# Will this change to a Trainium2 kernel pass its check?

The kernel runs 3 model parts in a row (starcoder3, gmlpb, pe) on the 8 cores of one Trainium2 chip. It is written with Tile and Bass and kept as a source tree under src/, which a build step joins into one file. The check builds it, runs it in the instruction-level simulator with the race detector on, and compares the outputs with a reference. The source before the change passes.

## The change

~~~diff
--- a/src/common/vectors.py
+++ b/src/common/vectors.py
@@ -17,8 +17,9 @@
         for name, source in names:
             self.at[name] = (page, self.used[page], len(blocks))
             for first, size in blocks:
-                row, at = rows[self.used[page] : self.used[page] + 1, 0:size], self.k.pid * own + first
-                dmas.append((row, self.k.ins[source][bass.ds(at, size)].unsqueeze(0)))
+                for col in range(0, 128, size):
+                    row = rows[self.used[page] : self.used[page] + 1, col : col + size]
+                    dmas.append((row, self.k.ins[source][bass.ds(self.k.pid * own + first, size)].unsqueeze(0)))
                 self.used[page] += 1
         assert self.used[page] <= 128
         return dmas
--- a/src/gmlpb/config.py
+++ b/src/gmlpb/config.py
@@ -4,4 +4,5 @@
 KT = WIDTH // P
 OWN = HALF // CORES
 BLOCKS = ((0, 128), (128, 64))
+WIDE = 256
 
--- a/src/gmlpb/features.py
+++ b/src/gmlpb/features.py
@@ -1,8 +1,7 @@
 from src.common.kern import ACT, OP
 from src.common.norm_rows import inverse_root
 from src.common.order import section
-from src.common.rows import by_tile, natural
-from src.gmlpb.config import BLOCKS, KT, OWN, P, TILES
+from src.gmlpb.config import BLOCKS, CORES, KT, OWN, P, TILES, WIDE
 def gates(k, b):
     m = k.mem
     with section(k, f"gm_gates{b}"):
@@ -27,14 +26,13 @@
 def values(k, b):
     m = k.mem
     with section(k, f"gm_values{b}"):
-        for i, (first, size) in enumerate(BLOCKS):
-            psum = k.bank(4 + i)[0:size, :]
+        for i in range(2):
+            psum = k.bank(4 + i)
             for kt in range(KT):
-                h = natural(m[f"gm_h{b}{kt // (KT // 2)}"][:, kt % (KT // 2), :, :], 0, TILES)
-                w = m[f"gm_wv{b}"][:, kt, first : first + size]
-                last = k.pe.matmul(by_tile(psum), w, h, start=kt == 0, stop=kt == KT - 1)
+                h = m[f"gm_h{b}{kt // (KT // 2)}"][:, kt % (KT // 2), :, :].rearrange("q c r -> q (c r)")
+                last = k.pe.matmul(psum, m[f"gm_wv{b}"][:, kt, P * i : P * i + P], h, start=kt == 0, stop=kt == KT - 1)
             k.ACT.wait(k.PE.mark(last))
-            out, bias = m[f"gm_u{i}"][:], k.vec(f"gm_bv{b}", i)[0:size]
+            out, bias = m[f"gm_u{i}"][:], k.vec(f"gm_bv{b}", i)
             k.over(k.ACT.mark(k.act.activation(out, psum, ACT.Gelu_apprx_tanh, bias=bias, scale=1.0)), 4 + i, f"gm_u{i}")
 def normalize(k, b):
     m, roots = k.mem, []
@@ -50,35 +48,37 @@
             for i in range(2):
                 t = 2 * half + i
                 args = mv[:, t, 0:1], mv[:, t, 1:2], OP.subtract, OP.mult
-                done = k.DVE.mark(k.dve.tensor_scalar(m[f"gm_n{half}"][:, i, :], m["gm_v"][:, t, :], *args))
+                for out, first in ((slice(0, OWN), 0), (slice(OWN, WIDE), BLOCKS[1][0])):
+                    done = k.DVE.mark(k.dve.tensor_scalar(m[f"gm_n{half}"][:, i, out], m["gm_v"][:, t, first:], *args))
             k.over(done, f"gm_n{half}")
 def mix(k, b):
     m = k.mem
     with section(k, f"gm_mix{b}"):
         for half in range(2):
-            for i, (first, size) in enumerate(BLOCKS):
-                psum = k.bank(4 + i)[0:size, :]
+            for i in range(2):
                 for j in range(2):
-                    n, w = m[f"gm_n{half}"][:, j, first : first + size], m[f"gm_wposT{b}"][:, 2 * half + j, :]
-                    last = k.pe.matmul(psum, n, w, start=half + j == 0, stop=half + j == 2)
+                    n, w = m[f"gm_n{half}"][:, j, P * i : P * i + P], m[f"gm_wposT{b}"][:, 2 * half + j, :]
+                    last = k.pe.matmul(k.bank(4 + i), n, w, start=half + j == 0, stop=half + j == 2)
                 if half:
-                    gate(k, b, i, size, psum, k.PE.mark(last))
-def gate(k, b, i, size, psum, ready):
+                    gate(k, b, i, k.PE.mark(last))
+def gate(k, b, i, ready):
     m = k.mem
     k.DVE.wait(ready)
-    z, c, gain = m[f"gm_z{i}"][:], m[f"gm_c{b}{i}"][:], k.vec(f"gm_gs{b}", i)[0:size]
-    k.over(k.DVE.mark(k.dve.scalar_tensor_tensor(z, psum, gain, c, OP.mult, OP.add)), 4 + i)
+    z, c, gain = m[f"gm_z{i}"][:], m[f"gm_c{b}{i}"][:], k.vec(f"gm_gs{b}", i)
+    k.over(k.DVE.mark(k.dve.scalar_tensor_tensor(z, k.bank(4 + i), gain, c, OP.mult, OP.add)), 4 + i)
     k.DVE.wait_own()
     k.over(k.DVE.mark(k.dve.tensor_tensor(z, z, m[f"gm_u{i}"][:], OP.mult)), f"gm_z{i}")
-def output(k, b):
+def send(k, b, meet):
+    m, pattern = k.mem, "R q (S f) -> S q R f"
+    meet.scatter(m[f"gm_zr{b}0"][:], m["gm_z0"][:], pattern)
+    half, received = BLOCKS[1][1], m[f"gm_zr{b}1"]
+    pairs = [(received[:half, 1:, :], m["gm_z1"][:half, :], None), (received[half:, :CORES, :], m["gm_z1"][half:, :], None)]
+    meet.exchanges(pairs, rearrange=pattern)
+def output(k, b, psum):
     m = k.mem
-    with section(k, f"gm_output{b}"):
-        for i in range(2):
-            for t in range(TILES):
-                z, w = m[f"gm_z{i}"][:, P * t : P * t + P], m[f"gm_wout{b}{i}"][:]
-                last = k.PE.mark(k.pe.matmul(k.bank(t), z, w, start=i == 0, stop=i == 1))
-                if i:
-                    line, copy = ((k.ACT, k.act.copy), (k.DVE, k.dve.tensor_copy))[t % 2]
-                    line.wait(last)
-                    k.over(line.mark(copy(m[f"gm_part{t}"][:], k.bank(t))), t, f"gm_part{t}")
+    pairs = [(m[f"gm_zr{b}0"][:, r, :], m[f"gm_wouta{b}"][:, r, :]) for r in range(CORES)]
+    pairs += [(m[f"gm_zr{b}1"][:, 2 * i + 1, :], m[f"gm_woutb{b}"][:, i, :]) for i in range(CORES // 2)]
+    for i, (z, w) in enumerate(pairs):
+        last = k.pe.matmul(psum, z, w, start=i == 0, stop=i == len(pairs) - 1)
+    return last
 
--- a/src/gmlpb/layer.py
+++ b/src/gmlpb/layer.py
@@ -13,11 +13,16 @@
         turn_vectors(k, 1, 5, scaled=[("pe_b_q", SCALE)])
 def weights(k):
     for b in range(2):
-        k.stream.send(loads.w_in(k, b) + loads.w_out(k, b) + [loads.positions(k, b)])
+        k.stream.send(loads.w_in(k, b) + [loads.positions(k, b)])
     k.stream.send(loads.late_biases(k))
+def late_weights(k, g):
+    (a0, b0), (a1, b1) = (loads.w_out(k, b) for b in range(2))
+    some = ([], [a0], [b0, b1], [a1])[g]
+    if some:
+        k.stream.send(some)
 def buffers(k, b):
     m = k.mem
-    return [m[f"gm_h{b}0"][:], m[f"gm_h{b}1"][:], m[f"gm_allstats{b}"][:]] + [m[f"gm_recv{b}{t}"][:] for t in range(TILES)]
+    return [m[f"gm_{name}"][:] for name in (f"h{b}0", f"h{b}1", f"allstats{b}", f"zr{b}0", f"zr{b}1")]
 def block(k, b, x, meet, late):
     m = k.mem
     rows.stats(k, b, x)
@@ -47,18 +52,16 @@
     warm(k, 2, f"mix{b}", bank=3)
     features.normalize(k, b)
     features.mix(k, b)
-    features.output(k, b)
-    pairs = [(m[f"gm_recv{b}{t}"][:], m[f"gm_part{t}"][:]) for t in range(TILES)]
-    for some in (pairs[:2], pairs[2:3], pairs[3:]):
-        meet.scatter_rows(*some)
+    features.send(k, b, meet)
     k.rest.fill(f"gm_parts{b}")
 def run(k):
     m = k.mem
     rows_ = lambda t: m["sc_y0" if t < TILES else "sc_y0_last"][16 * t : 16 * t + 16, :]
     low = Output(k, "y0_low", rows_, 512, k.outs[0][:, 0:512], range(TILES + 1))
     outs = buffers(k, 0) + buffers(k, 1) + k.rest.buffers(range(2)) + [low.all[:]]
-    with meeting(k, outs, n=len(outs) - 3) as meet:
+    with meeting(k, outs, n=len(outs) - 1, phases=2, roots=1) as meet:
         block(k, 0, lambda: m["sc_y0"][0:ROWS, :], meet, lambda: low.send(meet))
+        meet.phase_over()
         pe_layer.early_loads(k)
         rows.collect(k, 0, "gm_x")
         block(k, 1, lambda: m["gm_x"][:], meet, lambda: k.rest.send(meet, range(2)))
--- a/src/gmlpb/loads.py
+++ b/src/gmlpb/loads.py
@@ -1,5 +1,5 @@
 from concourse import bass
-from src.gmlpb.config import BLOCKS, HALF, OWN, P, ROWS
+from src.gmlpb.config import BLOCKS, HALF, OWN, P, ROWS, WIDE
 def vectors(k):
     pairs = []
     for b in range(2):
@@ -21,20 +21,22 @@
         row = k.ins[f"gmlpb_b_out{b}"][:].unsqueeze(0).to_broadcast([ROWS, 512])
         out.append((f"gm_bo{b}", [(k.mem[f"gm_bo{b}"][:], row)]))
         row = k.ins[f"gmlpb_b_pos{b}"].rearrange("p o -> o p").to_broadcast([P, 512])
-        out.append((f"gm_bp{b}", [(k.mem[f"gm_bp{b}"][:], row)]))
+        out.append((f"gm_bpos{b}", [(k.mem[f"gm_bpos{b}"][:], row)]))
     return out
 def positions(k, b):
     return f"gm_wpos{b}", [(k.mem[f"gm_wpos{b}"][:], k.ins[f"gmlpb_w_pos{b}"].rearrange("(t q) p -> q t p", q=P))]
 def w_in(k, b):
     w = k.ins[f"gmlpb_w_in{b}"].rearrange("(k p) f -> p k f", p=P)
-    loads = []
-    for name, first in (("wg", HALF), ("wv", 0)):
-        loads.append((f"gm_{name}{b}", [(k.mem[f"gm_{name}{b}"][:], w[:, :, bass.ds(k.pid * OWN + first, OWN)])]))
-    return loads
+    gates, values = k.mem[f"gm_wg{b}"], k.mem[f"gm_wv{b}"]
+    cols = lambda first, size: w[:, :, bass.ds(k.pid * OWN + first, size)]
+    first, size = BLOCKS[1]
+    twice = [(values[:, :, 0:OWN], cols(0, OWN)), (values[:, :, OWN:WIDE], cols(first, size))]
+    return [(f"gm_wg{b}", [(gates[:], cols(HALF, OWN))]), (f"gm_wv{b}", twice)]
 def w_out(k, b):
-    w = k.ins[f"gmlpb_w_out{b}"]
-    return [
-        (f"gm_wout{b}{i}", [(k.mem[f"gm_wout{b}{i}"][:], w[bass.ds(k.pid * OWN + first, size), :])])
-        for i, (first, size) in enumerate(BLOCKS)
-    ]
+    w, (first, size) = k.ins[f"gmlpb_w_out{b}"], BLOCKS[1]
+    one, two = k.mem[f"gm_wouta{b}"], k.mem[f"gm_woutb{b}"]
+    by_core = w.rearrange("(r f) n -> f r n", f=OWN)
+    by_pair = w.rearrange("(i h f) n -> h f i n", h=2, f=OWN)
+    halves = [(two[size * h : size * h + size], by_pair[h, first : first + size]) for h in range(2)]
+    return [(f"gm_wouta{b}", [(one[:], by_core[0:first])]), (f"gm_woutb{b}", halves)]
 
--- a/src/gmlpb/plan.py
+++ b/src/gmlpb/plan.py
@@ -1,5 +1,5 @@
 from src.common.kern import BF16, F32
-from src.gmlpb.config import KT, OWN, P, ROWS, TILES
+from src.gmlpb.config import CORES, KT, OWN, P, ROWS, TILES, WIDE
 from src.starcoder3.plan import RA, RB, RC, RD, SLOT
 def place(k, places):
     at, end = k.mem.place, places["end"]
@@ -7,13 +7,14 @@
         last = f"gm_{b}"
         slot, wide, small = RC + SLOT * b + 1024, RC + SLOT * (2 + b) + 1024, RC + SLOT * 4 + 1024
         at(f"gm_wg{b}", [128, KT, OWN], BF16, slot, ("sc_upA", last))
-        at(f"gm_wv{b}", [128, KT, OWN], BF16, slot + 1536, ("sc_upA", last))
-        at(f"gm_wout{b}0", [128, 512], BF16, slot + 3072, ("sc_upA", last))
-        at(f"gm_wout{b}1", [64, 512], BF16, slot + 4096, ("sc_upA", last))
+        at(f"gm_wv{b}", [128, KT, WIDE], BF16, slot + 1536, ("sc_upA", last))
+        at(f"gm_wouta{b}", [128, CORES, 512], BF16, RD + (10240, 27648)[b], ("gm_0", last))
+        at(f"gm_woutb{b}", [128, CORES // 2, 512], BF16, RD + (18432, 22528)[b], ("gm_0", last))
         at(f"gm_wposT{b}", [128, TILES, 512], BF16, wide, ("sc_upA", last))
-        at(f"gm_c{b}1", [64, 512], BF16, wide + 4096, ("sc_upA", last))
+        at(f"gm_c{b}1", [128, 512], BF16, wide + 4096, ("sc_upA", last))
         at(f"gm_c{b}0", [128, 512], BF16, small + 1024 * b, ("sc_upA", last))
         at(f"gm_wpos{b}", [128, TILES, 512], BF16, RB + SLOT * (3 + b) + 1024, ("sc_upA", "sc_upB"))
+        at(f"gm_bpos{b}", [P, 512], BF16, RB + SLOT * (3 + b) + 5120, ("sc_upA", "sc_upB"))
     for b in range(2):
         at(f"gm_bg{b}", [1, OWN], BF16, end + 1024 + 384 * b, ("start", "gm_1"))
         at(f"gm_bo{b}", [ROWS, 512], BF16, places["bias0"] + 1024 * b, ("sc_upA", "gm_1"))
@@ -22,24 +23,19 @@
     low, high = RA, RA + 12800
     for half in range(2):
         at(f"gm_h0{half}", [128, KT // 2, 8, ROWS], BF16, low + 2048 * half, ("gm_0", "gm_1"))
-        at(f"gm_h1{half}", [128, KT // 2, 8, ROWS], BF16, RD + 25600 + 2048 * half, ("gm_0", "gm_1"))
+        at(f"gm_h1{half}", [128, KT // 2, 8, ROWS], BF16, high + 7680 + 2048 * half, ("gm_0", "gm_1"))
         at(f"gm_h_own{half}", [128, KT // 2, ROWS], BF16, high + 3072 + 256 * half, ("gm_0", "gm_1"))
+        at(f"gm_n{half}", [128, 2, WIDE], BF16, low + 5632 + 1024 * half, ("gm_0", "gm_1"))
+        at(f"gm_u{half}", [128, 512], BF16, low + 7680 + 1024 * half, ("gm_0", "gm_1"))
+        at(f"gm_z{half}", [128, 512], BF16, low + 9728 + 1024 * half, ("gm_0", "gm_1"))
     at("gm_v", [128, TILES, OWN], BF16, low + 4096, ("gm_0", "gm_1"))
-    for half in range(2):
-        at(f"gm_n{half}", [128, 2, OWN], BF16, low + 5632 + 768 * half, ("gm_0", "gm_1"))
-    at("gm_u0", [128, 512], BF16, low + 7168, ("gm_0", "gm_1"))
-    at("gm_u1", [64, 512], BF16, low + 8192, ("gm_0", "gm_1"))
-    at("gm_z0", [128, 512], BF16, low + 9216, ("gm_0", "gm_1"))
-    at("gm_z1", [64, 512], BF16, low + 10240, ("gm_0", "gm_1"))
-    at("gm_stats", [128, TILES, 6], F32, low + 11264, ("gm_0", "gm_1"))
-    at("gm_allstats0", [128, 8, TILES, 6], F32, low + 11360, ("gm_0", "gm_1"))
-    at("gm_allstats1", [128, 8, TILES, 6], F32, RD + 33792, ("gm_0", "gm_1"))
+    at("gm_stats", [128, TILES, 6], F32, low + 11776, ("gm_0", "gm_1"))
+    for b in range(2):
+        at(f"gm_allstats{b}", [128, 8, TILES, 6], F32, (low + 11872, high + 3584)[b], ("gm_0", "gm_1"))
+        at(f"gm_zr{b}0", [128, CORES, ROWS], BF16, high + 4608 + 1024 * b, ("gm_0", "gm_1"))
+        at(f"gm_zr{b}1", [128, CORES + 1, ROWS], BF16, high + (11776, 13824)[b], ("gm_0", "gm_1"))
     at("gm_x", [ROWS, 512], F32, high, ("gm_0", "gm_1"))
     at("gm_rows_n", [ROWS, 512], BF16, high + 2048, ("gm_0", "gm_1"))
-    for t in range(TILES):
-        at(f"gm_part{t}", [128, 512], BF16, high + 3584 + 1024 * t, ("gm_0", "gm_1"))
-        at(f"gm_recv0{t}", [128, 512], BF16, high + 7680 + 1024 * t, ("gm_0", "gm_1"))
-        at(f"gm_recv1{t}", [128, 512], BF16, RD + 29696 + 1024 * t, ("gm_0", "gm_1"))
     at("gm_y", [ROWS, 512], BF16, high + 16384, ("gm_1", "end"))
     at("turn_temp", [128, KT * ROWS], F32, high + 17408, ("gm_0", "end"))
 
--- a/src/gmlpb/positions.py
+++ b/src/gmlpb/positions.py
@@ -1,14 +1,14 @@
 from src.common.flip import flip
 from src.common.kern import OP
 from src.common.order import Ring, section
-from src.gmlpb.config import BLOCKS, P, TILES
+from src.gmlpb.config import P, TILES
 def permute(k, b):
     m = k.mem
     with section(k, f"gm_permute{b}"):
-        for q in range(TILES):
-            out = m[f"gm_wperm{b}"][:, q, :].rearrange("q (c t p) -> q c t p", t=TILES, p=16)
-            raw = m[f"gm_wpos{b}"][:, q, :].rearrange("q (t c p) -> q c t p", t=TILES, p=16)
-            k.POOL.mark(k.pool.tensor_copy(out, raw))
+        pairs = [(m[f"gm_wperm{b}"][:, q, :], m[f"gm_wpos{b}"][:, q, :]) for q in range(TILES)]
+        for out, raw in (*pairs, (m[f"gm_bp{b}"][:], m[f"gm_bpos{b}"][:])):
+            out = out.rearrange("q (c t p) -> q c t p", t=TILES, p=16)
+            k.POOL.mark(k.pool.tensor_copy(out, raw.rearrange("q (t c p) -> q c t p", t=TILES, p=16)))
 def transpose(k, b, half):
     m = k.mem
     with section(k, f"gm_transpose{b}{half}"):
@@ -19,7 +19,8 @@
             view, turned = flip(k, bank, blocks, m["ident"][:], P)
             line, copy = lines[i]
             line.wait(turned)
-            banks.free(line.mark(copy(m[f"gm_wposT{b}"][:, :, P * q : P * q + P], view)))
+            out = m[f"gm_wposT{b}"][:].rearrange("k n (c t p) -> k n t c p", t=TILES, p=16)[:, :, q]
+            banks.free(line.mark(copy(out, view.rearrange("k n (c p) -> k n c p", p=16))))
         banks.over(k)
 def constants(k, b):
     m = k.mem
@@ -28,10 +29,9 @@
         for t in range(TILES):
             last = k.pe.matmul(sums, m["ones"][:], m[f"gm_wposT{b}"][:, t, :], start=t == 0, stop=t == TILES - 1)
         k.DVE.wait(k.PE.mark(last))
-        for i, (first, size) in enumerate(BLOCKS):
-            bias, c = k.vec(f"gm_bs{b}", i)[0:size], m[f"gm_c{b}{i}"]
-            args = sums[0:size, :], bias, m[f"gm_bp{b}"][0:size, :], OP.mult, OP.add
-            last = k.DVE.mark(k.dve.scalar_tensor_tensor(c[:], *args))
+        for i in range(2):
+            bias, c = k.vec(f"gm_bs{b}", i), m[f"gm_c{b}{i}"]
+            last = k.DVE.mark(k.dve.scalar_tensor_tensor(c[:], sums, bias, m[f"gm_bp{b}"][:], OP.mult, OP.add))
             k.over(last, f"gm_c{b}{i}")
         k.over(last, 4)
 
--- a/src/gmlpb/rows.py
+++ b/src/gmlpb/rows.py
@@ -1,10 +1,9 @@
-from src.common.collect import add_parts
 from src.common.flip import turn_rows
 from src.common.kern import OP
 from src.common.norm_rows import center_scale, row_stats
 from src.common.order import Ring, section
-from src.common.setup import idle
-from src.gmlpb.config import KT, ROWS, TILES
+from src.gmlpb import features
+from src.gmlpb.config import KT, ROWS
 def stats(k, b, x):
     with section(k, f"gm_rowstats{b}"):
         small = k.mem["small"]
@@ -26,9 +25,7 @@
 def collect(k, b, out):
     m = k.mem
     with section(k, f"gm_collect{b}"):
-        spare, received = Ring([1]), [m[f"gm_recv{b}{t}"][:] for t in range(TILES)]
-        psum, summed = add_parts(k, 0, received, ROWS, [], lambda i: i > 1 and idle(k, 1, spare))
-        spare.over(k)
-        k.DVE.wait(summed)
+        psum = k.bank(0)[0:ROWS, :]
+        k.DVE.wait(k.PE.mark(features.output(k, b, psum)))
         k.over(k.DVE.mark(k.dve.tensor_tensor(m[out][:], m["gm_x"][:], psum, OP.add)), out, 0)
 
--- a/src/schedule.py
+++ b/src/schedule.py
@@ -17,7 +17,7 @@
     with k.tc.manual_schedule():
         program(k)
 GAPS = {"low0": 1, "low1": 1, "gm_norm": 2, "gm_h": 3, "gm_stats00": 1, "gm_stats01": 1, "gm_stats1": 2}
-GAPS |= {"gm_parts0": 3, "gm_parts1": 2, "pe_norm": 2, "pe_h": 2}
+GAPS |= {"gm_parts0": 2, "gm_parts1": 2, "pe_norm": 2, "pe_h": 3}
 def program(k):
     k.rest = Rest(k, GAPS)
     setup.identity(k)
--- a/src/starcoder3/layer.py
+++ b/src/starcoder3/layer.py
@@ -110,6 +110,7 @@
             gm_positions.permute(k, b)
         for g in range(PIECES):
             up.blocks(k, B, range(g, g + 1))
+            gm_layer.late_weights(k, g)
         low_columns(k, range(B.first, TILES - 1), meet)
         gm_positions.transpose(k, 0, 0)
         k.rest.fill("low0")
--- a/src/starcoder3/plan.py
+++ b/src/starcoder3/plan.py
@@ -31,7 +31,7 @@
         at(f"sc_low_part{t}", [128, 512], BF16, RB + SLOT * t, ("sc_upB", "gm_0"))
         at(f"sc_low_recv{t}", [128, 512], BF16, RC + SLOT * t, ("sc_upA", "gm_0"))
         at(f"sc_high_part{t}", [128, 512 * (COLS - 1)], BF16, RB + SLOT * t + 1024, ("gm_0", "gm_1" if t < 2 else "pe_in"))
-        at(f"sc_high_recv{t}", [128, 512 * (COLS - 1)], BF16, RD + 5120 * t, ("gm_0", "end"))
+        at(f"sc_high_recv{t}", [128, 512 * (COLS - 1)], BF16, RD + 5120 * t, ("gm_0" if t < 2 else "pe_in", "end"))
     at("sc_affine", [128, 4, KT], F32, places["end"] + 2560, ("start", "sc_upA"))
     at("vec_rows1", [128, 128], BF16, places["end"] + 2944, ("start", "sc_upA"))
     at("sc_affine_raw", [4 * PIECES, P * PIECE], BF16, RC + 4 * SLOT + 1280, ("start", "sc_ln1"))
~~~

## Review

The diff replaces meet.scatter_rows with meet.scatter and meet.exchanges and opens the meeting in src/gmlpb/layer.py with phases=2, roots=1 and n=len(outs) - 1, then calls meet.phase_over. Where are these methods defined and which other places use them?

~~~text
$ grep -rnE 'phase_over|phases|roots|def (exchanges|exchange|scatter|scatter_rows|meeting|gather)|meeting\(|meet\.' src
src/starcoder3/down.py:16:        meet.scatter_rows(*some)
src/starcoder3/layer.py:28:    with meeting(k, outs, phases=1) as meet:
src/starcoder3/layer.py:52:    with meeting(k, outs) as meet:
src/starcoder3/layer.py:107:    with meeting(k, [m[f"sc_low_recv{t}"][:] for t in range(TILES)]) as meet:
src/starcoder3/kv.py:34:    meet.scatter(m["sc_k_raw"][:], m["sc_k_dup"][:].rearrange("q s t -> q (s t)"), "R q (S t) -> S q R t")
src/starcoder3/kv.py:35:    meet.scatter(m["sc_v"][:], own, "R t p (S f) -> S (R p) t f", source=m["sc_v_dup"][:])
src/starcoder3/attend.py:62:        meet.scatter_rows((k.mem[f"sc_recv{t}"][:], k.mem[f"sc_part{t}"][:]))
src/starcoder3/ln1.py:46:        meet.gather_turned(k.mem[f"sc_h1{chunk.name}{g}"][:], k.mem[f"sc_h1{chunk.name}_own{g}"])
src/starcoder3/residual.py:38:        meet.gather_turned(k.mem[f"sc_h2{name}{g}"][:], k.mem[f"sc_h2{name}_own{g}"])
src/pe/layer.py:17:        meet.scatter_rows((k.mem[f"pe_recv{t}{j}"][:], k.mem[f"pe_part{t}{j}"][:]))
src/pe/layer.py:18:def gather(k, meet, name):
src/pe/layer.py:20:        meet.gather_turned(k.mem[f"{name}{half}"][:], k.mem[f"{name}_own{half}"])
src/pe/layer.py:28:    roots = [one.all[:] for one in (y1, *high)] + [half[:] for half in halves]
src/pe/layer.py:29:    outs = [m[f"pe_h{i}"][:] for i in range(2)] + recv + [m[f"pe_h2{i}"][:] for i in range(2)] + roots
src/pe/layer.py:31:    with meeting(k, outs + k.rest.buffers(range(2, 5)), n=n, phases=2, roots=len(roots)) as meet:
src/pe/layer.py:66:        meet.phase_over()
src/common/root.py:8:        meet.to_root(self.all[:], pieces)
src/common/root.py:19:        meet.to_root(buffer[:], pieces)
src/common/exchange.py:6:    def __init__(self, k, cc, n, phases, roots):
src/common/exchange.py:8:        self.locals, self.root_locals = list(cc.sems[n : n + phases]), list(cc.sems[n + phases : n + phases + roots])
src/common/exchange.py:9:        self.local = self.locals.pop(0) if phases else None
src/common/exchange.py:26:    def exchange(self, out, mine, source=None, **pattern):
src/common/exchange.py:28:    def exchanges(self, triples, **pattern):
src/common/exchange.py:35:    def phase_over(self):
src/common/exchange.py:40:    def gather(self, out, mine, pattern):
src/common/exchange.py:42:    def scatter(self, out, mine, pattern, source=None):
src/common/exchange.py:44:    def gather_turned(self, all_, own):
src/common/exchange.py:46:    def scatter_rows(self, *pairs):
src/common/exchange.py:49:def meeting(k, outs, stream=None, n=None, phases=0, roots=0):
src/common/exchange.py:51:    with k.tc.collective(replica_groups=EVERYONE, shared_outs=outs, sems=n + phases + roots, stream=stream) as cc:
src/common/exchange.py:52:        one = Meeting(k, cc, n, phases, roots)
src/common/exchange.py:55:        one.phase_over()
src/gmlpb/layer.py:27:        meet.gather(m[f"gm_h{b}{half}"][:], m[f"gm_h_own{half}"][:], "R q b t -> S q b R t")
src/gmlpb/layer.py:33:    meet.gather(all_.rearrange("p c t s -> p c (t s)"), stats, "R p f -> S p R f")
src/gmlpb/layer.py:53:        meet.scatter_rows(*some)
src/gmlpb/layer.py:60:    with meeting(k, outs, n=len(outs) - 3) as meet:
src/gmlpb/features.py:40:    m, roots = k.mem, []
src/gmlpb/features.py:47:            roots.append(inverse_root(k, mv[:, tiles.start : tiles.stop, 1]))
src/gmlpb/features.py:49:            k.DVE.wait(roots[half])
~~~

The grep showed methods of Meeting and the function meeting in src/common/exchange.py, on lines 6 to 55, with phases=2 and roots used before in src/pe/layer.py line 31. How are semaphores allotted to phases and roots, who waits on them, and what order does phase_over give?

~~~text
$ cat -n src/common/exchange.py | sed -n '1,70p'
1	from contextlib import contextmanager
2	from concourse import bass, mybir
3	from concourse.libnrt import PhysicalAddress, get_dma_mask_from_physical, logical_to_physical_core_id
4	from src.common.kern import CORES, EVERYONE
5	class Meeting:
6	    def __init__(self, k, cc, n, phases, roots):
7	        self.k, self.cc, self.turn, self.sources = k, cc, 0, []
8	        self.locals, self.root_locals = list(cc.sems[n : n + phases]), list(cc.sems[n + phases : n + phases + roots])
9	        self.local = self.locals.pop(0) if phases else None
10	    def to_root(self, out, pieces):
11	        sem, local = self.cc.sems[self.turn], self.root_locals.pop(0) if self.root_locals else None
12	        self.turn += 1
13	        for arm in self.k.tc.SwitchCoreId([mybir.EngineType.Pool]):
14	            rank = arm.logical % CORES
15	            places = [logical_to_physical_core_id(arm.logical - rank + r, arm.node_id_4) for r in range(CORES)]
16	            root = PhysicalAddress.from_phys(places[0], node_id=arm.node_id_4)
17	            masks = [get_dma_mask_from_physical(place, places[0]) for place in places]
18	            moves = []
19	            for piece, rows in pieces:
20	                moves.append(([bass.Src(rows)], [bass.Dst(piece(rank), rid=root.rid, pnc=root.pnc, write_sem=sem.sem)]))
21	            self.cc.remote_dma_fused([bass.RemoteDMATransfer(dma_engine_mask=masks[rank], pieces=moves)], local_sem=local)
22	            if local:
23	                self.cc.wait_inc(local, bin(masks[rank]).count("1"), acquire_for_writing=[rows for _, rows in pieces])
24	            if rank == 0:
25	                self.cc.wait_inc(sem, sum(bin(mask).count("1") for mask in masks), acquire=[out])
26	    def exchange(self, out, mine, source=None, **pattern):
27	        self.exchanges([(out, mine, source)], **pattern)
28	    def exchanges(self, triples, **pattern):
29	        sem, total = self.cc.sems[self.turn], 0
30	        self.turn += 1
31	        for out, mine, source in triples:
32	            total += self.cc.remote_dma_broadcast_einops(out, mine, remote_sem=sem, local_sem=self.local, **pattern)
33	            self.sources.append(mine if source is None else source)
34	        self.cc.wait_inc(sem, total, acquire=[out for out, _, _ in triples])
35	    def phase_over(self):
36	        if self.local and self.sources:
37	            n = len(self.sources) * self.k.nc.gpsimd.remote_dma_broadcast_local_sem_inc
38	            self.cc.wait_inc(self.local, n, acquire_for_writing=self.sources)
39	        self.local, self.sources = self.locals.pop(0) if self.locals else None, []
40	    def gather(self, out, mine, pattern):
41	        self.exchange(out, mine, repeat=pattern)
42	    def scatter(self, out, mine, pattern, source=None):
43	        self.exchange(out, mine, source, rearrange=pattern)
44	    def gather_turned(self, all_, own):
45	        self.gather(all_.rearrange("q c b t -> q c (b t)"), own[:].rearrange("q b t -> q (b t)"), "R q f -> S q R f")
46	    def scatter_rows(self, *pairs):
47	        self.exchanges([(received, parts, None) for received, parts in pairs], rearrange="R (S p) f -> S (R p) f")
48	@contextmanager
49	def meeting(k, outs, stream=None, n=None, phases=0, roots=0):
50	    n = n or len(outs)
51	    with k.tc.collective(replica_groups=EVERYONE, shared_outs=outs, sems=n + phases + roots, stream=stream) as cc:
52	        one = Meeting(k, cc, n, phases, roots)
53	        yield one
54	        assert one.turn == n and not one.root_locals, "a semaphore of the meeting is not used"
55	        one.phase_over()
~~~

The file showed that phase_over makes wait_inc on the local semaphore for the sources, and a send with local None has no such wait. Following the hunk of src/gmlpb/layer.py: which sends of block and run fall into each phase, and which send takes the single root semaphore?

~~~text
$ cat -n src/gmlpb/layer.py | sed -n '1,75p'
1	from src.common.exchange import meeting
2	from src.common.order import section
3	from src.common.root import Output
4	from src.common.setup import turn_vectors, warm
5	from src.gmlpb import features, loads, positions, rows
6	from src.gmlpb.config import ROWS, TILES
7	from src.pe import enter
8	from src.pe import layer as pe_layer
9	from src.pe.config import SCALE
10	from src.starcoder3 import down
11	def vectors(k):
12	    with section(k, "gm_vectors"):
13	        turn_vectors(k, 1, 5, scaled=[("pe_b_q", SCALE)])
14	def weights(k):
15	    for b in range(2):
16	        k.stream.send(loads.w_in(k, b) + loads.w_out(k, b) + [loads.positions(k, b)])
17	    k.stream.send(loads.late_biases(k))
18	def buffers(k, b):
19	    m = k.mem
20	    return [m[f"gm_h{b}0"][:], m[f"gm_h{b}1"][:], m[f"gm_allstats{b}"][:]] + [m[f"gm_recv{b}{t}"][:] for t in range(TILES)]
21	def block(k, b, x, meet, late):
22	    m = k.mem
23	    rows.stats(k, b, x)
24	    k.rest.fill("gm_norm")
25	    rows.turn(k, b, x)
26	    for half in range(2):
27	        meet.gather(m[f"gm_h{b}{half}"][:], m[f"gm_h_own{half}"][:], "R q b t -> S q b R t")
28	    rows.add_bias(k, b, x)
29	    positions.constants(k, b)
30	    k.rest.fill("gm_h")
31	    features.gates(k, b)
32	    stats, all_ = m["gm_stats"][:].rearrange("p t s -> p (t s)"), m[f"gm_allstats{b}"][:]
33	    meet.gather(all_.rearrange("p c t s -> p c (t s)"), stats, "R p f -> S p R f")
34	    if b:
35	        late()
36	    features.values(k, b)
37	    if b == 0:
38	        down.last_low_rows(k, 3)
39	        late()
40	    if b:
41	        enter.tables(k)
42	        k.rest.fill("gm_stats1")
43	    else:
44	        for half in range(2):
45	            positions.transpose(k, 1, half)
46	            k.rest.fill(f"gm_stats0{half}")
47	    warm(k, 2, f"mix{b}", bank=3)
48	    features.normalize(k, b)
49	    features.mix(k, b)
50	    features.output(k, b)
51	    pairs = [(m[f"gm_recv{b}{t}"][:], m[f"gm_part{t}"][:]) for t in range(TILES)]
52	    for some in (pairs[:2], pairs[2:3], pairs[3:]):
53	        meet.scatter_rows(*some)
54	    k.rest.fill(f"gm_parts{b}")
55	def run(k):
56	    m = k.mem
57	    rows_ = lambda t: m["sc_y0" if t < TILES else "sc_y0_last"][16 * t : 16 * t + 16, :]
58	    low = Output(k, "y0_low", rows_, 512, k.outs[0][:, 0:512], range(TILES + 1))
59	    outs = buffers(k, 0) + buffers(k, 1) + k.rest.buffers(range(2)) + [low.all[:]]
60	    with meeting(k, outs, n=len(outs) - 3) as meet:
61	        block(k, 0, lambda: m["sc_y0"][0:ROWS, :], meet, lambda: low.send(meet))
62	        pe_layer.early_loads(k)
63	        rows.collect(k, 0, "gm_x")
64	        block(k, 1, lambda: m["gm_x"][:], meet, lambda: k.rest.send(meet, range(2)))
65	    return low
~~~

The file src/common/exchange.py showed that an exchange adds its source to the phase that is open when it is issued. The hunk of src/gmlpb/plan.py moves many tiles: which tiles, offsets and lifetimes did src/gmlpb/plan.py place before, including lines the hunk leaves out?

~~~text
$ cat -n src/gmlpb/plan.py | sed -n '1,50p'
1	from src.common.kern import BF16, F32
2	from src.gmlpb.config import KT, OWN, P, ROWS, TILES
3	from src.starcoder3.plan import RA, RB, RC, RD, SLOT
4	def place(k, places):
5	    at, end = k.mem.place, places["end"]
6	    for b in range(2):
7	        last = f"gm_{b}"
8	        slot, wide, small = RC + SLOT * b + 1024, RC + SLOT * (2 + b) + 1024, RC + SLOT * 4 + 1024
9	        at(f"gm_wg{b}", [128, KT, OWN], BF16, slot, ("sc_upA", last))
10	        at(f"gm_wv{b}", [128, KT, OWN], BF16, slot + 1536, ("sc_upA", last))
11	        at(f"gm_wout{b}0", [128, 512], BF16, slot + 3072, ("sc_upA", last))
12	        at(f"gm_wout{b}1", [64, 512], BF16, slot + 4096, ("sc_upA", last))
13	        at(f"gm_wposT{b}", [128, TILES, 512], BF16, wide, ("sc_upA", last))
14	        at(f"gm_c{b}1", [64, 512], BF16, wide + 4096, ("sc_upA", last))
15	        at(f"gm_c{b}0", [128, 512], BF16, small + 1024 * b, ("sc_upA", last))
16	        at(f"gm_wpos{b}", [128, TILES, 512], BF16, RB + SLOT * (3 + b) + 1024, ("sc_upA", "sc_upB"))
17	    for b in range(2):
18	        at(f"gm_bg{b}", [1, OWN], BF16, end + 1024 + 384 * b, ("start", "gm_1"))
19	        at(f"gm_bo{b}", [ROWS, 512], BF16, places["bias0"] + 1024 * b, ("sc_upA", "gm_1"))
20	        at(f"gm_wperm{b}", [128, TILES, 512], BF16, RB + SLOT * (0 if b == 0 else 2) + 1024, ("sc_upA", "sc_upB"))
21	        at(f"gm_bp{b}", [P, 512], BF16, small + 2048 + 1024 * b, ("sc_upA", "gm_1"))
22	    low, high = RA, RA + 12800
23	    for half in range(2):
24	        at(f"gm_h0{half}", [128, KT // 2, 8, ROWS], BF16, low + 2048 * half, ("gm_0", "gm_1"))
25	        at(f"gm_h1{half}", [128, KT // 2, 8, ROWS], BF16, RD + 25600 + 2048 * half, ("gm_0", "gm_1"))
26	        at(f"gm_h_own{half}", [128, KT // 2, ROWS], BF16, high + 3072 + 256 * half, ("gm_0", "gm_1"))
27	    at("gm_v", [128, TILES, OWN], BF16, low + 4096, ("gm_0", "gm_1"))
28	    for half in range(2):
29	        at(f"gm_n{half}", [128, 2, OWN], BF16, low + 5632 + 768 * half, ("gm_0", "gm_1"))
30	    at("gm_u0", [128, 512], BF16, low + 7168, ("gm_0", "gm_1"))
31	    at("gm_u1", [64, 512], BF16, low + 8192, ("gm_0", "gm_1"))
32	    at("gm_z0", [128, 512], BF16, low + 9216, ("gm_0", "gm_1"))
33	    at("gm_z1", [64, 512], BF16, low + 10240, ("gm_0", "gm_1"))
34	    at("gm_stats", [128, TILES, 6], F32, low + 11264, ("gm_0", "gm_1"))
35	    at("gm_allstats0", [128, 8, TILES, 6], F32, low + 11360, ("gm_0", "gm_1"))
36	    at("gm_allstats1", [128, 8, TILES, 6], F32, RD + 33792, ("gm_0", "gm_1"))
37	    at("gm_x", [ROWS, 512], F32, high, ("gm_0", "gm_1"))
38	    at("gm_rows_n", [ROWS, 512], BF16, high + 2048, ("gm_0", "gm_1"))
39	    for t in range(TILES):
40	        at(f"gm_part{t}", [128, 512], BF16, high + 3584 + 1024 * t, ("gm_0", "gm_1"))
41	        at(f"gm_recv0{t}", [128, 512], BF16, high + 7680 + 1024 * t, ("gm_0", "gm_1"))
42	        at(f"gm_recv1{t}", [128, 512], BF16, RD + 29696 + 1024 * t, ("gm_0", "gm_1"))
43	    at("gm_y", [ROWS, 512], BF16, high + 16384, ("gm_1", "end"))
44	    at("turn_temp", [128, KT * ROWS], F32, high + 17408, ("gm_0", "end"))
~~~

The hunk of src/gmlpb/layer.py makes two phases, block 0 and block 1; the listing showed low.send first in line for the root semaphore, and collect missing for block 1; src/gmlpb/plan.py imports RA and RD. Where is collect for block 1, and which src lines place other tiles in RA or RD?

~~~text
$ grep -rnE '\bR[AD]\b|rows\.collect|collect\(k|\.collect\(|"pe_in"|early_loads|\bSLOT =|gm_y|late_weights' src
src/starcoder3/plan.py:3:SLOT = 6144
src/starcoder3/plan.py:4:RA, RB, RC, RD, RE, RF, S = 0, 31232, 61952, 92672, 129536, 147968, 166400
src/starcoder3/plan.py:19:        at(f"sc_h2A{g}", [128, 8, PIECE, A.rows], BF16, RA + 3200 * g, ("sc_collectA", "sc_upA"))
src/starcoder3/plan.py:20:        at(f"sc_h2B{g}", [128, 8, PIECE, B.rows], BF16, RA + 12800 + 4608 * g, ("sc_collectA", "sc_upB"))
src/starcoder3/plan.py:26:        at(f"sc_hidB{b}", [128, 384], BF16, places["att"] + 3072 + 768 * b, ("sc_upA", "pe_in"))
src/starcoder3/plan.py:33:        at(f"sc_high_part{t}", [128, 512 * (COLS - 1)], BF16, RB + SLOT * t + 1024, ("gm_0", "gm_1" if t < 2 else "pe_in"))
src/starcoder3/plan.py:34:        at(f"sc_high_recv{t}", [128, 512 * (COLS - 1)], BF16, RD + 5120 * t, ("gm_0", "end"))
src/starcoder3/plan.py:46:        at(f"sc_wup{g}", [128, 6, 768], BF16, RD + 9216 * g, ("start", "sc_upB"))
src/starcoder3/plan.py:61:        at(f"sc_h1A{g}", [128, 8, PIECE, A.rows], BF16, RA + 3200 * g, ("start", "sc_q"))
src/starcoder3/plan.py:62:        at(f"sc_h1B{g}", [128, 8, PIECE, B.rows], BF16, RA + 12800 + 4608 * g, ("start", "sc_att"))
src/pe/layer.py:10:def early_loads(k):
src/pe/layer.py:23:    y1 = Output(k, "y1", lambda t: m["gm_y"][16 * t : 16 * t + 16, :], 512, k.outs[1][:, :], range(4))
src/pe/layer.py:32:        rows.collect(k, 1, "gm_y")
src/pe/layer.py:54:        owned.base(k, 0, lambda cols: m["gm_y"][0:48, :])
src/pe/plan.py:3:from src.starcoder3.plan import RA, RB, RC, RD, RE, RF, SLOT
src/pe/plan.py:6:    at("pe_wqkv", [128, KT, 384], BF16, RC, ("gm_1", "pe_in"))
src/pe/plan.py:8:    at("pe_wup", [128, KT, 512], BF16, RE + 8192, ("pe_in", "pe_mlp"))
src/pe/plan.py:9:    at("pe_wdown", [128, UP_BLOCKS, WIDTH], BF16, RF, ("pe_in", "pe_mlp"))
src/pe/plan.py:12:    at("pe_rot_raw", [128, 2, TILES, 32], BF16, RC + 2 * SLOT + 4096, ("gm_1", "pe_in"))
src/pe/plan.py:13:    at("pe_rot_wide", [128, 2, TILES, 128], BF16, RC + 2 * SLOT + 4480, ("gm_1", "pe_in"))
src/pe/plan.py:14:    at("pe_cos", [128, TOKENS], BF16, RC + 4 * SLOT, ("gm_1", "pe_in"))
src/pe/plan.py:15:    at("pe_sin", [128, TOKENS], BF16, RC + 4 * SLOT + 1024, ("gm_1", "pe_in"))
src/pe/plan.py:16:    at("pe_n", [ROWS, 512], BF16, places["h2own"], ("pe_in", "pe_in"))
src/pe/plan.py:18:        at(f"pe_h_own{i}", [128, HALF, ROWS], BF16, places["h2own"] + 1024 + 384 * i, ("pe_in", "pe_in"))
src/pe/plan.py:20:        at(f"pe_h{i}", [128, 8, HALF, ROWS], BF16, RA + 3072 * i, ("pe_in", "pe_in"))
src/pe/plan.py:21:        at(f"pe_h2{i}", [128, 8, HALF, ROWS], BF16, RA + 6144 + 3072 * i, ("pe_in", "pe_mlp"))
src/pe/plan.py:22:    at("pe_q", [128, TOKENS], BF16, s, ("pe_in", "pe_att"))
src/pe/plan.py:23:    at("pe_k", [128, TOKENS], BF16, s + 768, ("pe_in", "pe_att"))
src/pe/plan.py:24:    at("pe_v", [128, TILES, 128], BF16, s + 1536, ("pe_in", "pe_att"))
src/pe/plan.py:26:        at(f"pe_raw{i}", [128, TOKENS], BF16, s + 7680 + 768 * i, ("pe_in", "pe_in"))
src/pe/plan.py:31:        at(f"pe_turn{i}", [128, TOKENS], BF16, turn, ("pe_in", "pe_in"))
src/pe/plan.py:35:            at(f"pe_part{t}{j}", [128, 512], BF16, RA + 12800 + 2048 * t + 1024 * j, ("pe_att", "pe_mlp"))
src/pe/plan.py:36:            at(f"pe_recv{t}{j}", [128, 512], BF16, RA + 18944 + 2048 * t + 1024 * j, ("pe_in", "pe_mlp"))
src/pe/plan.py:37:    at("pe_x4", [ROWS, WIDTH], F32, RA + 25088, ("pe_mid", "pe_mlp"))
src/pe/plan.py:38:    at("pe_n2", [ROWS, WIDTH], BF16, RD + 29696, ("pe_mid", "pe_mid"))
src/pe/plan.py:41:        at(f"pe_y{j}", [ROWS, 512], BF16, RD + 31744 + 1024 * j, ("pe_mlp", "end"))
src/pe/plan.py:42:        at(f"pe_out{j}", [128, TILES, 512], BF16, RB + SLOT + 3072 * j, ("pe_in", "end"))
src/pe/enter.py:9:        row_stats(k, [lambda: k.mem["gm_y"][0:ROWS, :]], stats_, small[:, 48:50])
src/pe/enter.py:12:    with section(k, "pe_in"):
src/pe/enter.py:13:        ready = center_scale(k, m["pe_n"][:], m["gm_y"][0:ROWS, :], m["small"][:, 48:50])
(49 lines in all)
~~~

The lifetimes in src/gmlpb/plan.py are named stages, such as gm_0 and gm_1. Where are the stages ordered, and where are place, over and bank defined?

~~~text
$ grep -rnE 'STAGES|def (place|over|bank|stage|free|vec|fill|buffers|send|section|reach|close)\b|\.stage\(|advance|"sc_upB"|mem\.(go|enter|at_|stage|upto|phase|begin|end)|class ' src
src/stages.py:1:STAGES = """start sc_ln1 sc_kv sc_q sc_att sc_collectA sc_upA sc_upB gm_0 gm_1
src/stages.py:3:WHEN = {name: i for i, name in enumerate(STAGES)}
src/starcoder3/down.py:13:def send(k, meet, which, tiles):
src/starcoder3/config.py:12:class Chunk:
src/starcoder3/kv.py:31:def send(k, meet):
src/starcoder3/q.py:15:class Queries:
src/starcoder3/q.py:51:    def over(self):
src/starcoder3/plan.py:5:def place(k, s):
src/starcoder3/plan.py:20:        at(f"sc_h2B{g}", [128, 8, PIECE, B.rows], BF16, RA + 12800 + 4608 * g, ("sc_collectA", "sc_upB"))
src/starcoder3/plan.py:31:        at(f"sc_low_part{t}", [128, 512], BF16, RB + SLOT * t, ("sc_upB", "gm_0"))
src/starcoder3/plan.py:46:        at(f"sc_wup{g}", [128, 6, 768], BF16, RD + 9216 * g, ("start", "sc_upB"))
src/starcoder3/rest.py:8:class Rest:
src/starcoder3/rest.py:11:    def fill(self, gap):
src/starcoder3/rest.py:22:    def buffers(self, tiles):
src/starcoder3/rest.py:24:    def send(self, meet, tiles):
src/starcoder3/attend.py:28:class Woven:
src/starcoder3/attend.py:60:def send(k, meet, tiles):
src/starcoder3/ln1.py:44:def send(k, meet, chunk):
src/pe/plan.py:4:def place(k, places):
src/common/parts.py:1:class Parts:
src/common/kern.py:9:class Engine:
src/common/kern.py:20:class Kern:
src/common/kern.py:41:    def over(self, points, *names):
src/common/kern.py:49:    def bank(self, i):
src/common/arena.py:19:class Placed:
src/common/arena.py:25:class Arena:
src/common/arena.py:31:    def place(self, name, shape, dtype, offset, life):
src/common/stream.py:1:class Stream:
src/common/stream.py:13:    def send(self, loads, **how):
src/common/order.py:2:class Line:
src/common/order.py:18:class Ring:
src/common/order.py:26:    def free(self, points, at=None):
src/common/order.py:28:    def over(self, k):
src/common/order.py:33:def section(k, name):
src/common/setup.py:7:def place(k, offset):
src/common/root.py:2:class Output:
src/common/root.py:6:    def send(self, meet):
src/common/root.py:12:class LastOutput:
src/common/root.py:15:    def send(self, meet, i):
src/common/rope.py:2:class Rotation:
(52 lines in all)
~~~

The first grep placed collect for block 1 at src/pe/layer.py line 32, one line after the meeting there, and pe_recv tiles at RA + 18944; the second placed Placed and Arena in src/common/arena.py and stages in src/stages.py. Is that collect inside the meeting, and which outs does the meeting claim?

~~~text
$ cat -n src/pe/layer.py | sed -n '8,70p'
8	from src.pe import attend, enter, loads, mlp, owned, qkv
9	from src.pe.config import COLS, TILES
10	def early_loads(k):
11	    k.stream.send([loads.tables(k), loads.w_qkv(k), loads.weights(k, "o")])
12	def late_loads(k):
13	    k.stream.send([loads.repeated(k, "pe_scales", ("ls_a", "ls_m")), loads.repeated(k, "pe_bias", ("b_o", "b_down"))])
14	    k.stream.send([loads.weights(k, "down"), loads.weights(k, "up")])
15	def send_parts(k, meet, pieces):
16	    for t, j in pieces:
17	        meet.scatter_rows((k.mem[f"pe_recv{t}{j}"][:], k.mem[f"pe_part{t}{j}"][:]))
18	def gather(k, meet, name):
19	    for half in range(2):
20	        meet.gather_turned(k.mem[f"{name}{half}"][:], k.mem[f"{name}_own{half}"])
21	def run(k, before):
22	    m = k.mem
23	    y1 = Output(k, "y1", lambda t: m["gm_y"][16 * t : 16 * t + 16, :], 512, k.outs[1][:, :], range(4))
24	    halves = [m[f"pe_out{j}"] for j in range(COLS)]
25	    y2 = LastOutput(k, halves, lambda t, cols: m[f"pe_y{cols.start // 512}"][16 * t : 16 * t + 16, :], k.outs[2], range(TILES))
26	    recv = [m[f"pe_recv{t}{j}"][:] for t in range(TILES) for j in range(COLS)]
27	    high = [k.rest.output(range(2))] + [k.rest.output(range(t, t + 1)) for t in range(2, 5)]
28	    roots = [one.all[:] for one in (y1, *high)] + [half[:] for half in halves]
29	    outs = [m[f"pe_h{i}"][:] for i in range(2)] + recv + [m[f"pe_h2{i}"][:] for i in range(2)] + roots
30	    n = len(outs) + len(recv) + 2
31	    with meeting(k, outs + k.rest.buffers(range(2, 5)), n=n, phases=2, roots=len(roots)) as meet:
32	        rows.collect(k, 1, "gm_y")
33	        k.rest.fill("pe_norm")
34	        enter.stats(k)
35	        enter.norm(k)
36	        gather(k, meet, "pe_h")
37	        k.rest.send(meet, range(2, 4))
38	        y1.send(meet)
39	        k.rest.fill("pe_h")
40	        late_loads(k)
41	        k.rest.sums(5)
42	        for one in (*before, y1):
43	            one.write()
44	        qkv.run(k)
45	        table(k, ACT.Exp)
46	        k.rest.send(meet, range(4, 5))
47	        high[0].send(meet)
48	        attend.run(k, k.rest.pieces(3))
49	        send_parts(k, meet, [(t, j) for t in range(TILES) for j in range(COLS)])
50	        k.rest.sums(2)
51	        k.sends.hold([f"pe_recv{TILES - 1}{COLS - 1}"])
52	        high[1].send(meet)
53	        high[0].write()
54	        owned.base(k, 0, lambda cols: m["gm_y"][0:48, :])
55	        warm(k, 6, "pe_parts")
56	        with section(k, "pe_mid"):
57	            sums, turns, spare = Ring([0, 1]), Ring([2, 3]), Ring([4])
58	            owned.collect_attention(k, sums)
59	            idle(k, 8, spare)
60	            owned.norm(k, turns)
61	            sums.over(k)
62	            turns.over(k)
63	            spare.over(k)
64	        table(k, ACT.Gelu_apprx_tanh)
65	        gather(k, meet, "pe_h2")
66	        meet.phase_over()
67	        with section(k, "pe_scale"):
68	            owned.scale(k, 1)
69	        for one in high[2:]:
70	            one.send(meet)
~~~

The list of src/ classes named Placed and Arena in src/common/arena.py. How does a tile there take over the bytes of an earlier one, and what is checked between two lives?

~~~text
$ cat -n src/common/arena.py | sed -n '1,75p'
1	import math
2	from concourse import mybir
3	from src.stages import WHEN
4	SLAB = 207 * 1024
5	BANKS = {
6	    "scores": (0, 1),
7	    "turned": (2, 3),
8	    "mixed": 4,
9	    "beside": (5, 6, 7),
10	    "first_norm": (0, 1, 2, 3),
11	    "queries": (2, 3, 4, 5, 6, 7),
12	    "turn_a": (1, 2, 3),
13	    "hidden": (0, 1, 2, 3, 4, 5),
14	    "sums_b": (6, 7),
15	    "turn_b": (0, 1, 6, 7),
16	    "low": (4, 5, 6),
17	    "rest": (6, 7),
18	}
19	class Placed:
20	    def __init__(self, name, handle, touch):
21	        self.name, self.handle, self.touch, self.shape = name, handle, touch, handle.shape
22	    def __getitem__(self, key):
23	        self.touch(self.name, self.handle)
24	        return self.handle[key]
25	class Arena:
26	    def __init__(self, nc, touch):
27	        self.nc, self.touch = nc, touch
28	        self.base = -(-nc.sbuf_base // 32) * 32
29	        nc.alloc_sbuf_tensor("arena", [128, SLAB], mybir.dt.uint8)
30	        self.placed, self.tensors = [], {}
31	    def place(self, name, shape, dtype, offset, life):
32	        size, life = math.prod(shape[1:]) * mybir.dt.size(dtype), (WHEN[life[0]], WHEN[life[1]])
33	        assert offset % 32 == 0 and offset + size <= SLAB, (name, offset, size)
34	        for other, at, length, lives in self.placed:
35	            apart = at + length <= offset or offset + size <= at or lives[1] < life[0] or life[1] < lives[0]
36	            assert apart, f"{name} {offset, size, life} meets {other} {at, length, lives}"
37	        self.placed.append((name, offset, size, life))
38	        handle = self.nc.alloc_sbuf_tensor_at(name, list(shape), dtype, offset=self.base + offset)
39	        self.tensors[name] = Placed(name, handle, self.touch)
40	    def __getitem__(self, name):
41	        return self.tensors[name]
~~~

collect for block 1 runs inside the pe meeting, and Arena.place compares declared lives. Open hazards: zr10 (RA+12800+5632, 1024 bytes) meets pe_recv00 (RA+18944); woutb1 (RD+22528) meets sc_high_recv4 (RD+20480, 5120 bytes). Does touch in src/common/kern.py enforce more than those lives?

~~~text
$ cat -n src/common/kern.py | sed -n '1,75p'
1	from concourse import mybir
2	from src.common.arena import Arena
3	from src.common.order import Line
4	BF16, F32 = mybir.dt.bfloat16, mybir.dt.float32
5	OP, ACT = mybir.AluOpType, mybir.ActivationFunctionType
6	AX = mybir.AxisListType
7	CORES = 8
8	EVERYONE = [list(range(CORES))]
9	class Engine:
10	    def __init__(self, k, engine, line):
11	        self.k, self.engine, self.line = k, engine, line
12	    def __getattr__(self, name):
13	        method = getattr(self.engine, name)
14	        def call(*args, **kwargs):
15	            for operand in (*args, *kwargs.values()):
16	                if hasattr(operand, "tensor"):
17	                    self.k.users.setdefault(operand.tensor.name, set()).add(self.line)
18	            return method(*args, **kwargs)
19	        return call
20	class Kern:
21	    def __init__(self, tc, ins, outs):
22	        self.tc, self.nc, self.ins, self.outs = tc, tc.nc, ins, outs
23	        nc = tc.nc
24	        self.pid = nc.sync.partition_id()
25	        self.section_id, self.touched, self.listed, self.users = 0, None, None, {}
26	        self.mem = Arena(nc, self.touch)
27	        self.banks = [nc.alloc_psum_tensor(f"bank{i}", [128, 512], F32) for i in range(8)]
28	        engines = (("pe", nc.tensor), ("act", nc.scalar), ("dve", nc.vector), ("pool", nc.gpsimd))
29	        self.lines = [Line(self, engine, name + "_line") for name, engine in engines]
30	        self.PE, self.ACT, self.DVE, self.POOL = self.lines
31	        self.pe, self.act, self.dve, self.pool = (Engine(self, line.engine, line) for line in self.lines)
32	        self.sp = nc.sync
33	    def touch(self, name, tensor):
34	        if self.touched is not None:
35	            self.touched[name] = tensor
36	    def ends(self, tensor):
37	        lines = self.users.get(tensor[:].tensor.name, ())
38	        if not lines or any(not line.count for line in lines):
39	            lines = self.lines
40	        return [(line, line.count) for line in lines if line.count]
41	    def over(self, points, *names):
42	        points = points if isinstance(points, list) else [points]
43	        if all(point[2] == self.section_id for point in points):
44	            for name in names:
45	                self.listed[name] = points
46	    def affine(self, name, tiles):
47	        i = ("g_a", "b_a", "g_m", "b_m").index(name)
48	        return self.mem["sc_affine"][:, i, tiles.start : tiles.stop]
49	    def bank(self, i):
50	        self.touch(i, self.banks[i])
51	        return self.banks[i][:]
52	    def bank16(self, i):
53	        return self.bank(i).bitcast(BF16)
~~~

The meeting in src/common/exchange.py passes outs to k.tc.collective as shared_outs. Where does the library define collective, shared_outs and the wait_inc that acquires, so as to show when peers may write them?

~~~text
$ grep -rnE 'shared_outs|def collective|def wait_inc|acquire_for_writing|def remote_dma_broadcast_einops|remote_dma_broadcast_local_sem_inc' lib/concourse
(library or docs, not printed)
~~~

src/common/kern.py showed that touch records names for the open section and enforces no lives. The library grep pointed to lib/concourse/tile.py lines 629 to 678 for collective. What does opening a collective do to shared_outs, here pe_recv00 and sc_high_recv4, while collect still reads the overlapped bytes?

~~~text
$ cat -n lib/concourse/tile.py | sed -n '606,684p'
(library or docs, not printed)
~~~

The library lines did not show what opening does to shared_outs; they showed that a wait_inc on one of the block's own semaphores (not a kept one), without block_collective, is a marker on Pool that itself executes nothing. So the sc_high_recv4 send at src/pe/layer.py line 46 may not follow the pe_h arrivals, while collect reads woutb1. Which Pool work in src/, notably for qkv.run, stands ahead of it?

~~~text
$ grep -rnE 'POOL|k\.pool|Rotation\(' src
src/starcoder3/q.py:18:        self.rotation = Rotation(k, "half_turn", self.raws, [f"sc_turn{i}" for i in range(4)], None)
src/starcoder3/residual.py:9:    k.pool.dma_start(out=x1[:], in_=row.to_broadcast([chunk.rows, WIDTH]), accum_op=OP.add, max_dma_last_dim=3072)
src/pe/qkv.py:19:        rotation = Rotation(k, "pair_turn", raws, [f"pe_turn{i}" for i in range(4)], banks)
src/schedule.py:16:    k.sends = Stream(k, "pool", k.pool, 0)
src/common/kern.py:30:        self.PE, self.ACT, self.DVE, self.POOL = self.lines
src/common/norm_rows.py:19:    k.POOL.wait(k.DVE.mark(k.dve.tensor_scalar(variance, variance, eps, None, OP.add)))
src/common/norm_rows.py:20:    return k.POOL.mark(k.pool.tensor_tensor(variance, variance, k.mem["minus_half"][:rows, :cols], OP.pow))
src/common/setup.py:23:        k.POOL.mark(k.pool.memset(k.mem["minus_half"][:], -0.5))
src/common/setup.py:27:        k.pool.memset(m["ones"][:], 1.0)
src/common/setup.py:28:        k.pool.memset(m["vec_rows1"][:], 0.0)
src/common/consts.py:4:    k.POOL.mark(k.pool.memset(out, value))
src/common/consts.py:5:    k.POOL.wait_own()
src/common/consts.py:6:    k.POOL.mark(k.pool.affine_select(out, out, pattern, op, fill, base=base, channel_multiplier=step))
src/common/consts.py:24:    k.POOL.mark(k.pool.memset(out, 0.0))
src/common/consts.py:27:        k.POOL.wait_own()
src/common/consts.py:28:        k.POOL.mark(k.pool.affine_select(middle, middle, [[-1, 16]], OP.not_equal, 1.0, base=-16 * c, channel_multiplier=1))
src/gmlpb/positions.py:11:            k.POOL.mark(k.pool.tensor_copy(out, raw))
~~~

The grep showed Pool work in src/common/norm_rows.py, setup.py, consts.py and src/gmlpb/positions.py, but no POOL or k.pool line in src/pe/qkv.py, where Rotation is built. It did not show what else Rest.send waits for, so that stays open. Does the check report a peer's sc_high_recv4 write against the read of woutb1?

## Verdict

1. The change sends z by rows and sums it in collect from zr, wouta and woutb. The meeting turns fit: outs fall by four, and each block sends one turn fewer, so n=len(outs)-1. Local completions are announced by phase_over or to_root.
2. Arena.place compares declared lives. src/pe/layer.py opens the pe meeting at line 31 and calls collect for block 1 at line 32, so gm_1 tiles are read after the pe_in outs are offered to peers.
3. zr10 starts at RA+12800+5632=18432 and is 1024 bytes long, so it meets pe_recv00 at RA+18944. The pe_part sends follow attention, which likely needs pe_h from every core and hence each core's finished collect: likely harmless.
4. woutb1 occupies RD+22528 to 26624. sc_high_recv4 occupies RD+20480 to 25600. Before, sc_high_recv lived from gm_0, and gm_h10 and gm_recv1 began at RD+25600 and RD+29696, clear of it.
5. Now a peer may send sc_high_recv4 at line 46. The wait_inc for pe_h, on the meeting's own semaphore and without block_collective, is a Pool marker that itself executes nothing, and src/pe/qkv.py has no POOL or k.pool line. The ready signal precedes this core's collect, so nothing read orders its read of woutb1 before that write.
6. Still open: src/starcoder3/rest.py, the release of sc_wup before late_weights, and the section bookkeeping. Step 5 weighs most: likely a data race.

Forecast: data race.

## The check

~~~text
tile_stack_starcoder3_gmlpb_pe.py: 50 modules, 2016 lines
E   concourse.bass_interp.WorkerRaceCondition: Worker process crashed during simulation: 1 (exit code 1), 3 (exit code 1), 4 (exit code 1), 5 (exit code 1), 6 (exit code 1), 7 (exit code 1), 8 (exit code 1)
E   Worker 1 raised bass_rust.RaceCondition: Multi-core race on timed_kernel/sc_high_recv4_254: prior op issued by core 0, current op issued by core 2 (detected on core 0)
E   WRITE(timed_kernel/sc_high_recv4_254) without proper synchronization with prior op READ(timed_kernel/gm_woutb1_272) which is core 0 PE instruction #1315, but this WRITE is only synchronized with core 0 PE instructions through #1294.
E   Prior Instruction I-4439 :  PE Matmult wait:S[collective_1_88]>=80 out=[dt.float32@bank0_set:[[512, 64], [1, 512]]] in=[dt.bfloat16@timed_kernel/gm_woutb1_272_set:[[2048, 128], [1, 512]], dt.bfloat16@timed_kernel/gm_zr11_305_set+64:[[576, 128], [1, 64]]] start_tensor_calc=False stop_tensor_calc=False tile_size=(128, 64) tile_position=(0, 0)  layer=timed_kernel
E   Current Instruction I-5747 :  PL RemoteDMABroadcastHostgenTriggerAnt wait:S[act_line]>=124 out=[dt.bfloat16@timed_kernel/sc_high_recv4_254_set:[[2560, 128], [1, 2560]]] in=[dt.bfloat16@timed_kernel/sc_high_part4_253_set:[[2560, 128], [1, 2560]]] contiguous_bytes=5120 remote_sem=128 remote_sem_name=collective_9_88 local_sem_update=SyncUpdate(sync_type='semaphore', id=149, ant_name='collective_30_88', update_mode='sem-add-imm', update_value=16, update_reg=None) src_stride_d=4194304 src_stride_i=262144 src_stride_j=0 dst_stride_s=4194304 dst_stride_i=262144 dst_stride_j=0 dim_i=16 dim_j=1 dst_shared=False cce=0 cce_dtype=0 replica_group_size=8 port_peer_only=False  layer=timed_kernel
E   Prior READ AP: PhysicalAccessPattern(ap=[[2048, 128], [1, 512]], offset=0, dtype=dt.bfloat16, dynamic_ap_info=None, memref='timed_kernel/gm_woutb1_272', memsetref='timed_kernel/gm_woutb1_272_set', shape_register=None, bass_ap=None)
E   Current WRITE AP: PhysicalAccessPattern(ap=[[2560, 16], [1, 2560]], offset=81920, dtype=dt.bfloat16, dynamic_ap_info=None, memref='timed_kernel/sc_high_recv4_254', memsetref='timed_kernel/sc_high_recv4_254_set', shape_register=None, bass_ap=None)
E   Shadow view of prior READ:1900
E   Shadow view of current WRITE:2000
E   Prior Instruction Traceback:
E     File "test_sim_stack_starcoder3_gmlpb_pe.py", line 1161, in test_tile_stack_starcoder3_gmlpb_pe
E       _rtest()
E     File "test_sim_stack_starcoder3_gmlpb_pe.py", line 867, in test_tile_stack_starcoder3_gmlpb_pe
E       _ret = tile_stack_starcoder3_gmlpb_pe_kernel(tc, ins, outs)
E     File "src/main.py:7, in tile_stack_starcoder3_gmlpb_pe_kernel
E       schedule__run(common_kern__Kern(tc, ins, outs))
E     File "src/schedule.py:18, in schedule__run
E       schedule__program(k)
E     File "src/schedule.py:29, in schedule__program
E       pe_layer__run(k, [low])
E     File "src/pe/layer.py:32, in pe_layer__run
E       gmlpb_rows__collect(k, 1, "gm_y")
E     File "src/gmlpb/rows.py:29, in gmlpb_rows__collect
E       k.DVE.wait(k.PE.mark(gmlpb_features__output(k, b, psum)))
E     File "src/gmlpb/features.py:82, in gmlpb_features__output
E       last = k.pe.matmul(psum, z, w, start=i == 0, stop=i == len(pairs) - 1)
E     File "src/common/kern.py:18, in call
E       return method(*args, **kwargs)
E   Current Instruction Traceback:
E     File "test_sim_stack_starcoder3_gmlpb_pe.py", line 1161, in test_tile_stack_starcoder3_gmlpb_pe
E       _rtest()
E     File "test_sim_stack_starcoder3_gmlpb_pe.py", line 867, in test_tile_stack_starcoder3_gmlpb_pe
E       _ret = tile_stack_starcoder3_gmlpb_pe_kernel(tc, ins, outs)
E     File "src/main.py:7, in tile_stack_starcoder3_gmlpb_pe_kernel
E       schedule__run(common_kern__Kern(tc, ins, outs))
E     File "src/schedule.py:18, in schedule__run
E       schedule__program(k)
E     File "src/schedule.py:29, in schedule__program
E       pe_layer__run(k, [low])
E     File "src/pe/layer.py:46, in pe_layer__run
...
E       trigger = self.tc.nc.gpsimd.remote_dma_broadcast_einops(
E     File "concourse/bass.py", line 830, in remote_dma_broadcast_einops
E   (The other workers' errors are in this exception's `raised`, and on stderr.)
1 failed
~~~

## Finding the cause

The check showed core 2's sc_high_recv4 write unordered against core 0's woutb1 read at src/pe/layer.py line 32; the Pool send waits for act_line. Moving collect ahead of the meeting would help if the ready signal waits for earlier reads. Which lines of lib/concourse/tile.py describe the ready signal and shared_outs?

~~~text
$ grep -rnE 'ready signal|shared_outs|ready_signal' lib/concourse/tile.py
(library or docs, not printed)
~~~

src/gmlpb/rows.py runs collect inside section, imported from src/common/order.py. Does section declare its reads to Tile, so that a collective opened after it sees the reads of woutb1 and zr10?

~~~text
$ cat -n src/common/order.py | sed -n '1,70p'
1	from contextlib import contextmanager
2	class Line:
3	    def __init__(self, k, engine, name):
4	        self.k, self.engine, self.count = k, engine, 0
5	        self.sem = k.tc.alloc_semaphore(name)
6	    def mark(self, instruction):
7	        instruction.then_inc(self.sem, 1)
8	        self.count += 1
9	        return self, self.count, self.k.section_id
10	    def wait(self, *points):
11	        for point in points:
12	            if isinstance(point, list):
13	                self.wait(*point)
14	            elif point and point[2] == self.k.section_id:
15	                self.engine.wait_ge(point[0].sem, point[1])
16	    def wait_own(self):
17	        self.engine.wait_ge(self.sem, self.count)
18	class Ring:
19	    def __init__(self, buffers):
20	        self.buffers, self.credit, self.turn, self.at = list(buffers), [None] * len(buffers), 0, 0
21	    def take(self, writer):
22	        self.at = self.turn % len(self.buffers)
23	        self.turn += 1
24	        writer.wait(self.credit[self.at])
25	        return self.buffers[self.at]
26	    def free(self, points, at=None):
27	        self.credit[self.at if at is None else at] = points
28	    def over(self, k):
29	        for name, points in zip(self.buffers, self.credit):
30	            if points:
31	                k.over(points, name)
32	@contextmanager
33	def section(k, name):
34	    k.section_id += 1
35	    for line in k.lines:
36	        line.count = 0
37	    k.touched, k.listed, k.users, done = {}, {}, {}, {}
38	    with k.tc.tile_critical(name=name, done=done):
39	        yield
40	        unnamed = set(k.users) - {tensor[:].tensor.name for tensor in k.touched.values()}
41	        assert not unnamed, f"{unnamed} not named in the section: Tile would wait for everything"
42	        for name, tensor in k.touched.items():
43	            points = k.listed.get(name) or k.ends(tensor)
44	            for point in points:
45	                done.setdefault((point[0].sem, point[1]), []).append(tensor[:])
46	        for line in k.lines:
47	            if line.count:
48	                done.setdefault((line.sem, line.count), [])
49	    k.touched = k.listed = None
~~~

src/common/order.py lines 43 to 45 hand Tile, for each touched tile, the point at which the section has finished with it. The grep pointed to lib/concourse/tile.py lines 2329 to 2528, where shared_outs becomes shared_aps. Does the ready signal wait for earlier accesses to those bytes, also through another tile's name?

~~~text
$ cat -n lib/concourse/tile.py | sed -n '2412,2490p'
(library or docs, not printed)
~~~

The send of sc_high_recv4 goes through k.rest.send, and k.rest.buffers lists that tile for the outs of the meeting; both are defined in src/starcoder3/rest.py by the earlier grep. Does that file read any meeting state that opening the meeting after collect would disturb?

~~~text
$ cat -n src/starcoder3/rest.py | sed -n '1,60p'
1	from src.common.arena import BANKS
2	from src.common.order import Ring, section
3	from src.common.parts import Parts
4	from src.common.root import Output
5	from src.starcoder3 import down
6	from src.starcoder3.config import A, B, COLS, TILES
7	PIECES = COLS - 1
8	class Rest:
9	    def __init__(self, k, gaps):
10	        self.k, self.gaps, self.made, self.sent, self.summed, self.turn = k, gaps, 0, 0, 0, 0
11	    def fill(self, gap):
12	        k, groups = self.k, range(self.made, min(self.made + self.gaps[gap], PIECES * TILES))
13	        if not groups:
14	            return
15	        self.turn += 1
16	        with section(k, f"sc_rest{self.turn}"):
17	            parts = Parts(k, Ring(BANKS["rest"]), ("act",))
18	            for g in groups:
19	                down.group(k, parts, g // PIECES, 1 + g % PIECES)
20	            parts.banks.over(k)
21	        self.made = groups.stop
22	    def buffers(self, tiles):
23	        return [self.k.mem[f"sc_high_recv{t}"][:] for t in tiles]
24	    def send(self, meet, tiles):
25	        assert tiles.stop * PIECES <= self.made
26	        down.send(self.k, meet, "high", tiles)
27	        self.sent = tiles.stop
28	    def sums(self, n):
29	        k, steps = self.k, range(self.summed, self.summed + n)
30	        assert self.sent >= (A.n if steps.stop <= PIECES else TILES)
31	        with section(k, f"sc_sums{self.summed}"):
32	            banks = Ring(BANKS["rest"])
33	            for i in steps:
34	                down.high_rows(k, (A, B)[i // PIECES], 1 + i % PIECES, banks)
35	            banks.over(k)
36	        self.summed = steps.stop
37	    def pieces(self, n):
38	        steps = range(self.summed, self.summed + n)
39	        self.summed = steps.stop
40	        return [lambda banks, i=i: down.high_rows(self.k, (A, B)[i // PIECES], 1 + i % PIECES, banks) for i in steps]
41	    def output(self, tiles):
42	        k = self.k
43	        chunk = A if tiles.start < B.first else B
44	        def rows(t):
45	            first = 16 * (t - chunk.first)
46	            return k.mem[f"sc_x1{chunk.name}"][first : first + 16, 512:]
47	        out = k.outs[0][128 * tiles.start : 128 * tiles.stop, 512:]
48	        return Output(k, f"y0_high{tiles.start}", rows, 512 * PIECES, out, tiles)
~~~

The lines answered both in part: src/starcoder3/rest.py keeps k, the gaps and counts, no meeting state, and lib/concourse/tile.py gives the shared ins and outs to the first ready signal as its release, unless the replica groups are HBM pairs; those lines did not show overlap through another name, though the race detector compares addresses. Does running collect before the meeting opens give peers the missing order?

The detector names core 2's write of sc_high_recv4 (src/pe/layer.py line 46) against core 0's PE read of gm_woutb1 in collect (line 32). src/gmlpb/plan.py now places woutb1 at RD+22528 for 4096 bytes, inside which sc_high_recv4 (RD+20480, 5120 bytes) ends at RD+25600. The declared lives gm_1 and pe_in look apart, but line 31 opens the pe meeting, whose ready signal releases sc_high_recv4 to peers, before line 32 reads woutb1. The peer's trigger waits for act_line, its own copies, and is ordered with core 0's PE only through instruction 1294, while the read is 1315. zr10, whose last 512 bytes overlap pe_recv00, is read after the same release. Calling collect before the meeting puts these reads ahead of the ready signal.

~~~diff
--- a/src/pe/layer.py
+++ b/src/pe/layer.py
@@ -28,8 +28,8 @@
     roots = [one.all[:] for one in (y1, *high)] + [half[:] for half in halves]
     outs = [m[f"pe_h{i}"][:] for i in range(2)] + recv + [m[f"pe_h2{i}"][:] for i in range(2)] + roots
     n = len(outs) + len(recv) + 2
+    rows.collect(k, 1, "gm_y")
     with meeting(k, outs + k.rest.buffers(range(2, 5)), n=n, phases=2, roots=len(roots)) as meet:
-        rows.collect(k, 1, "gm_y")
         k.rest.fill("pe_norm")
         enter.stats(k)
         enter.norm(k)
~~~

The kernel likely builds and passes: the ready signal of the pe meeting then waits for the end of the reads of woutb1 and zr10, so each peer's write follows them. The remaining risk is another unordered access that the first race hid, or a wrong value that the run had not yet reached.

~~~text
tile_stack_starcoder3_gmlpb_pe.py: 50 modules, 2016 lines
Relative error of output 0 in the simulator: 5.286e-03
Relative error of output 1 in the simulator: 7.751e-03
Relative error of output 2 in the simulator: 8.249e-03
1 passed
~~~

The fix was run again with one part left out at a time (lines of the changed kernel):
- src/pe/layer.py:31: needed; without it: E   concourse.bass_interp.WorkerFailure: Worker process crashed during simulation: 1 (exit code 1), 2 (exit code 1), 3 (exit code 1), 4 (exit code 1), 5 (exit code 1), 6 (exit code 1), 7 (exit code 1)
- src/pe/layer.py:32: needed; without it: E   concourse.bass_interp.WorkerRaceCondition: Worker process crashed during simulation: 1 (exit code 1), 2 (exit code 1), 3 (exit code 1), 4 (exit code 1), 5 (exit code 1), 8 (exit code 1)

## Why

In src/gmlpb/plan.py the change places gm_woutb1 at RD+22528, 4096 bytes long, so it shares bytes with sc_high_recv4, which spans RD+20480 to RD+25600. Their declared lives do not overlap (one ends at gm_1, the other starts at pe_in), but src/pe/layer.py opened the pe meeting with sc_high_recv4 among its outs at line 31 and read gm_woutb1 in collect at line 32. RaceCondition named core 2's write against core 0's PE read, instruction 1315; the write was synchronized with PE only through 1294. With collect moved ahead of the meeting, the check passed. gm_zr10 likewise shares bytes with pe_recv00; the runs do not isolate whether that would race too.

In these runs, reading gm_woutb1 after opening the meeting that offered part of its bytes as sc_high_recv4 failed, reading it before held, and the original gm_recv1 tiles, read inside, lay clear of sc_high_recv4.

Read before the verdict: src/common/exchange.py:1-70, src/gmlpb/layer.py:1-75, src/gmlpb/plan.py:1-50, src/pe/layer.py:8-70, src/common/arena.py:1-75, src/common/kern.py:1-75, lib/concourse/tile.py:606-684.
